# Will this change to a Trainium2 kernel pass its check?

The kernel runs 3 model parts in a row (amd135, samvit, qwen05) on the 8 cores of one Trainium2 chip. It is written with Tile and Bass and kept as a source tree under src/, which a build step joins into one file. The check builds it, runs it in the instruction-level simulator with the race detector on, and compares the outputs with a reference. The source before the change passes.

## The change

~~~diff
--- a/src/amd135/attend.py
+++ b/src/amd135/attend.py
@@ -5,7 +5,7 @@
 def unit(k, r, i):
     kind, j = ORDER[i]
     if kind == "E" and j % 2 == 0:
-        k.pe.wait_ge(k.s.ka[r][j // 2], 16)
+        k.pe.wait_ge(k.s.kf, 48 * r + 8 * j + 16)
     {"E": scores.early, "L": scores.late, "T": scores.flip}[kind](k, r, j)
 def emit(k, r):
     s = k.s
--- a/src/amd135/columns.py
+++ b/src/amd135/columns.py
@@ -33,7 +33,7 @@
     pe.wait_ge(s.ex, m + 1)
     if w == 0:
         pe.wait_ge(s.va, r + 1)
-        pe.wait_ge((s.vr0, s.vr1)[r], 16)
+        pe.wait_ge(s.vf, 16 * r + 16)
         if 3 * r + g:
             pe.wait_ge(s.mi, 3 * r + g)
     for hd in range(2):
--- a/src/amd135/finish.py
+++ b/src/amd135/finish.py
@@ -1,9 +1,8 @@
-from src.amd135.config import LAYERS
 from src.common import exchange, sends
 def hand_over(k, value):
     t, s = k.t, k.s
     k.pool.wait_ge(s.x, value)
-    exchange.wait_credits(k, s.crd, LAYERS)
+    exchange.wait_credits(k, s.crd, 1)
     exchange.scatter_rows(k, t.xs[:], t.xb[:], s.xa, s.lxa)
     sends.to_rank0(k, lambda r: k.y0_all[:, r], t.xb[:], s.y0a, s.ly0)
 
--- a/src/amd135/gather.py
+++ b/src/amd135/gather.py
@@ -1,27 +1,40 @@
-from src.amd135.config import PAIRS
+from src.amd135.config import LAYERS, PAIRS
 from src.amd135.qkv import PIECES
 from src.common import exchange
+from src.common.kinds import BF, P
+def buffers(k):
+    shared = lambda name, shape: k.nc.dram_tensor(name, shape, BF, addr_space="Shared")
+    k.keys_all = [[shared(f"keys{r}{g}", [P, 8, 256]) for g in range(PIECES)] for r in range(LAYERS)]
+    k.values_all = [shared(f"values{r}", [P, 8, 780]) for r in range(LAYERS)]
 def keys_and_values(k, r):
     t, s = k.t, k.s
-    if r:
-        exchange.wait_credits(k, s.crd, r)
     for g in range(PIECES):
         k.pool.wait_ge(s.kt, 3 * r + g + 1)
         piece = t.kT[:, 2 * g : 2 * g + 2].rearrange("p c n -> p (c n)")
-        exchange.gather(k, t.kg[:, :, 256 * g : 256 * g + 256], piece, s.ka[r][g], s.lk)
+        exchange.gather(k, k.keys_all[r][g][:, :, :], piece, s.ka[r][g], s.lk)
     k.pool.wait_ge(s.va, r + 1)
-    exchange.gather_rows(k, t.vg, t.vA[:].rearrange("p h e -> p (h e)"), (s.vr0, s.vr1)[r], s.lv)
+    exchange.gather_rows(k, k.values_all[r][:, :, :], t.vA[:].rearrange("p h e -> p (h e)"), (s.vr0, s.vr1)[r], s.lv)
     in_order(k, r)
+def fetch(k, r):
+    t, s, sp = k.t, k.s, k.sp
+    if r:
+        sp.wait_ge(s.pvd, 12 * r)
+        sp.wait_ge(s.kl, 6 * r)
+    for g in range(PIECES):
+        sp.wait_ge(s.ka[r][g], exchange.SHARED)
+        sp.dma_start(t.kg[:, :, 256 * g : 256 * g + 256], k.keys_all[r][g][:, :, :]).then_inc(s.kf, 16)
+    sp.wait_ge((s.vr0, s.vr1)[r], exchange.SHARED)
+    sp.dma_start(t.vg[:], k.values_all[r][:, :, :]).then_inc(s.vf, 16)
 def in_order(k, r):
     t, s = k.t, k.s
     src = t.kg[:].rearrange("p r (h b i) -> p h b r i", h=PAIRS, b=8)
     for hp in range(PAIRS):
         if hp % 2 == 0:
-            k.pool.wait_ge(s.ka[r][hp // 2], exchange.ARRIVED)
+            k.pool.wait_ge(s.kf, 48 * r + 8 * hp + 16)
         out = t.kt[:, hp].rearrange("p (b r i) -> p b r i", b=8, r=8)
         k.pool.tensor_copy(out, src[:, hp]).then_inc(s.kl, 1)
-def release(k, r):
+def release(k):
     s = k.s
-    k.pool.wait_ge(s.pvd, 12 * r + 12)
+    k.pool.wait_ge(s.pvd, 12 * LAYERS)
     exchange.give_credits(k, s.crd, s.crl)
 
--- a/src/common/exchange.py
+++ b/src/common/exchange.py
@@ -1,9 +1,10 @@
 from src.common.kinds import CORES
 ARRIVED = 16
+SHARED = 32
 def gather(k, dst, src, arrived, left):
     k.pool.remote_dma_broadcast_einops(dst, src, remote_sem=arrived, local_sem=left, repeat="R p f -> S p R f")
 def gather_rows(k, dst, src, arrived, left):
-    k.pool.remote_dma_broadcast_einops(dst[:], src, remote_sem=arrived, local_sem=left, repeat="R (b i) f -> S (R i) b f", sizes={"i": 16})
+    k.pool.remote_dma_broadcast_einops(dst, src, remote_sem=arrived, local_sem=left, repeat="R (b i) f -> S (R i) b f", sizes={"i": 16})
 def scatter_rows(k, dst, src, arrived, left):
     k.pool.remote_dma_broadcast_einops(dst, src, remote_sem=arrived, local_sem=left, rearrange="R (S i) f -> S (R i) f", sizes={"i": 16})
 def give_credits(k, credit, left):
--- a/src/common/signals.py
+++ b/src/common/signals.py
@@ -1,7 +1,7 @@
 NAMES = """
 x xb ss ht tp rs cs st3 rv
 qkv rp kr va tk kt qt
-lk lv vr0 vr1 kl crd crl
+lk lv vr0 vr1 kf vf kl crd crl
 mx mxf st ex pvd mi tm mt o
 gu sg hid th hT2 dn
 hx rx lhx px lpx po xr
--- a/src/schedule.py
+++ b/src/schedule.py
@@ -40,14 +40,13 @@
     consts.load_turns(k)
     stream.fill_all(k, 1, first[1:3], used[1:])
     consts.load_masks(k)
-    k.sp.wait_ge(s.lk, 48)
+    gather.fetch(k, 0)
     stream.fill_all(k, 3, first[3:], used[3:])
-    k.sp.wait_ge(s.lv, 16)
     stream.fill_all(k, LOADS, second[0:3], used[LOADS:])
     k.sp.wait_ge(s.px, 16)
     stream.fill_all(k, LOADS + 3, second[3:], used[LOADS + 3 :])
     consts.load_later(k)
-    k.sp.wait_ge(s.lv, 32)
+    gather.fetch(k, 1)
     consts.load_bias(k)
     n, loads = sam_config.FIRST_LOAD, list(sam_plan.loads(k))
     stream.fill_all(k, n, loads[0:3], used[n:])
@@ -62,7 +61,8 @@
     stream.fill_all(k, q_config.FIRST_LOAD, q_plan.loads(k), used[3:])
 def amd135(k):
     s = k.s
-    tensors = k.used(AMD135) + [k.y0_all[:, :, :]]
+    shared = [d[:, :, :] for d in (*k.keys_all[0], *k.keys_all[1], *k.values_all)]
+    tensors = k.used(AMD135) + [k.y0_all[:, :, :]] + shared
     with k.tc.tile_critical(done=k.ended(tensors, (s.ep, s.ea, s.ev, s.eg, s.es))):
         feed(k)
         for r in range(LAYERS):
@@ -86,7 +86,8 @@
             out.turned(k, r, 1)
             out.product(k, r, 1, weight)
             out.residual(k, r)
-            gather.release(k, r)
+            if r == 1:
+                gather.release(k)
             norm.rms(k, 2 * r + 1, 2 * r + 1, consts.gain(k, 12 + 6 * r), EPS)
             halves.swap_rows(k, r, True)
             if r == 1:
@@ -95,8 +96,8 @@
             halves.send_part(k, r)
             halves.residual(k, r, k.t.xb[:] if r == LAYERS - 1 else k.t.x[:])
         finish.hand_over(k, 2 * LAYERS)
-        for sem, n in ((s.lk, 48), (s.lv, 16), (s.crl, 16)):
-            k.pool.wait_ge(sem, n * LAYERS)
+        for sem, n in ((s.lk, 48 * LAYERS), (s.lv, 16 * LAYERS), (s.crl, 16)):
+            k.pool.wait_ge(sem, n)
         k.pool.wait_ge(s.lxa, 16)
         k.pool.wait_ge(s.ly0, 4)
         k.close((s.dn, 4), (s.po, 2), (s.x, 4))
@@ -159,6 +160,7 @@
     nc = k.nc
     k.y1_all = nc.dram_tensor("y1_all", [P, CORES, 768], BF)
     k.y0_all = nc.dram_tensor("y0_all", [P, CORES, 768], BF)
+    gather.buffers(k)
     first_meeting(k)
     consts.load(k)
     consts.build(k)
~~~

## Review

The change moves the gathered keys and values of amd135 from SBUF into shared DRAM tensors and fetches them on the sp queue. Which order does src/schedule.py give to the sp feed, the pool gathers and the semaphores in amd135?

~~~text
$ cat -n src/schedule.py | sed -n '1,80p'
1	from concourse import mybir
2	from src.amd135 import attend, finish, gather, mlp, plan, qkv
3	from src.amd135.config import EPS, LAYERS, LOADS
4	from src.common import consts, halves, norm, out, pe, stream
5	from src.common.arena import RING
6	from src.common.kinds import BF, CORES, P
7	from src.qwen05 import begin, cache
8	from src.qwen05 import config as q_config
9	from src.qwen05 import finish as q_finish
10	from src.qwen05 import mix as q_mix
11	from src.qwen05 import mlp as q_mlp
12	from src.qwen05 import norm as q_norm
13	from src.qwen05 import out as q_out
14	from src.qwen05 import plan as q_plan
15	from src.qwen05 import qkv as q_qkv
16	from src.qwen05 import scores as q_scores
17	from src.samvit import attend as sam_attend
18	from src.samvit import config as sam_config
19	from src.samvit import finish as sam_finish
20	from src.samvit import mlp as sam_mlp
21	from src.samvit import plan as sam_plan
22	from src.samvit import qkv as sam_qkv
23	from src.samvit import swap
24	AMD135 = """ring kg vg kt eye mask maskw vecs cs csr x xb hT ra rb kr qr kT vA qT mE mL mT pT rs4 mix mixT sg hid hidT stat
25	xs brow hank turn mnew tabT vrow gains hank32 cs2 tq tabB kn hB rB pr po"""
26	SAMVIT = "ring eye vecs brow hank x xb hT kT vA qT mE mT pT rs4 mix mixT hid hidT stat lnst xs kp vp kn kpos xq hB pr po"
27	QWEN05 = """ring eye vecs turn ones ones32 mnew stat kpos xq pgh pgx yq qx qa qs qm qh qk qc qg qn vt ma mb mc nm d28 qw qwn rq qo
28	ph px sq hq yp ys yb yo"""
29	def first_meeting(k):
30	    t, nc = k.t, k.nc
31	    nc.gpsimd.memset(t.knock[:], 0.0)
32	    with k.tc.collective(replica_groups=[list(range(CORES))], shared_outs=[t.knocks[:]], sems=1) as cc:
33	        inc = cc.remote_dma_broadcast_einops(t.knocks[:], t.knock[:], remote_sem=cc.sems[0], repeat="R p f -> S p R f")
34	        cc.wait_inc(cc.sems[0], inc, acquire=[t.knocks[:]], block_collective=True)
35	def feed(k):
36	    s = k.s
37	    used = [None] * RING + plan.used(s, 0) + plan.used(s, 1)
38	    first, second = (list(plan.loads(k, r)) for r in range(LAYERS))
39	    stream.fill_all(k, 0, first[0:1], used)
40	    consts.load_turns(k)
41	    stream.fill_all(k, 1, first[1:3], used[1:])
42	    consts.load_masks(k)
43	    k.sp.wait_ge(s.lk, 48)
44	    stream.fill_all(k, 3, first[3:], used[3:])
45	    k.sp.wait_ge(s.lv, 16)
46	    stream.fill_all(k, LOADS, second[0:3], used[LOADS:])
47	    k.sp.wait_ge(s.px, 16)
48	    stream.fill_all(k, LOADS + 3, second[3:], used[LOADS + 3 :])
49	    consts.load_later(k)
50	    k.sp.wait_ge(s.lv, 32)
51	    consts.load_bias(k)
52	    n, loads = sam_config.FIRST_LOAD, list(sam_plan.loads(k))
53	    stream.fill_all(k, n, loads[0:3], used[n:])
54	    k.sp.wait_ge(s.pvd, 24)
55	    cache.load(k)
56	def feed_more(k):
57	    s = k.s
58	    used, n, loads = plan.used(s, 0)[5:] + plan.used(s, 1) + sam_plan.used(s), sam_config.FIRST_LOAD, list(sam_plan.loads(k))
59	    k.sp.wait_ge(s.xa, 16)
60	    stream.fill_all(k, n + 3, loads[3:], used)
61	    k.sp.wait_ge(s.lpv, 16)
62	    stream.fill_all(k, q_config.FIRST_LOAD, q_plan.loads(k), used[3:])
63	def amd135(k):
64	    s = k.s
65	    tensors = k.used(AMD135) + [k.y0_all[:, :, :]]
66	    with k.tc.tile_critical(done=k.ended(tensors, (s.ep, s.ea, s.ev, s.eg, s.es))):
67	        feed(k)
68	        for r in range(LAYERS):
69	            norm.rms(k, 2 * r, 2 * r, consts.gain(k, 6 * r), EPS)
70	            if r == 0:
71	                consts.build_turns(k)
72	                k.pe.wait_ge(s.ht, 2)
73	                pe.warm(k, 5, 8)
74	            qkv.products(k, r)
75	            qkv.turns(k, r)
76	            qkv.leave(k, r)
77	            if r == 0:
78	                consts.build_masks(k)
79	            gather.keys_and_values(k, r)
80	            if r == 1:
~~~

The lines show feed at 35 to 55: sp fills ring slots with waits from the list used, and fetch(k, 1) would stand behind the px wait, second[3:] and load_later. Which waits close the amd135 section?

~~~text
$ cat -n src/schedule.py | sed -n '80,159p'
80	            if r == 1:
81	                consts.spread_bias(k)
82	            attend.emit(k, r)
83	            weight = lambda c, r=r: stream.row(k, *plan.narrow(r, plan.WO + c), 768)
84	            out.product(k, r, 0, weight)
85	            out.turn(k, r, 1)
86	            out.turned(k, r, 1)
87	            out.product(k, r, 1, weight)
88	            out.residual(k, r)
89	            gather.release(k, r)
90	            norm.rms(k, 2 * r + 1, 2 * r + 1, consts.gain(k, 12 + 6 * r), EPS)
91	            halves.swap_rows(k, r, True)
92	            if r == 1:
93	                consts.build_later(k)
94	            mlp.emit(k, r)
95	            halves.send_part(k, r)
96	            halves.residual(k, r, k.t.xb[:] if r == LAYERS - 1 else k.t.x[:])
97	        finish.hand_over(k, 2 * LAYERS)
98	        for sem, n in ((s.lk, 48), (s.lv, 16), (s.crl, 16)):
99	            k.pool.wait_ge(sem, n * LAYERS)
100	        k.pool.wait_ge(s.lxa, 16)
101	        k.pool.wait_ge(s.ly0, 4)
102	        k.close((s.dn, 4), (s.po, 2), (s.x, 4))
103	def samvit(k):
104	    s = k.s
105	    tensors = k.used(SAMVIT) + [k.y1_all[:, :, :]]
106	    with k.tc.tile_critical(done=k.ended(tensors, (s.ep, s.ea, s.ev, s.eg, s.es))):
107	        feed_more(k)
108	        sam_finish.begin(k)
109	        norm.layer(k, sam_config.NORM, 0, sam_config.X0, sam_config.G_A, sam_config.B_A, sam_config.EPS)
110	        sam_qkv.products(k)
111	        sam_qkv.leave(k)
112	        swap.keys_and_values(k)
113	        cache.turn(k)
114	        sam_attend.emit(k)
115	        weight = lambda i: stream.row(k, *sam_plan.narrow(sam_plan.WO + i), 768)
116	        out.product(k, sam_config.ROUND, 0, weight, (sam_qkv.bias(k, sam_config.B_O), k.t.brow))
117	        out.turn(k, sam_config.ROUND, 1)
118	        out.turned(k, sam_config.ROUND, 1)
119	        out.product(k, sam_config.ROUND, 1, weight)
120	        out.residual(k, sam_config.ROUND)
121	        norm.layer(k, sam_config.NORM + 1, 1, sam_config.X0 + 1, sam_config.G_M, sam_config.B_M, sam_config.EPS)
122	        halves.swap_rows(k, sam_config.ROUND, False)
123	        sam_mlp.emit(k)
124	        halves.send_part(k, sam_config.ROUND)
125	        halves.residual(k, sam_config.ROUND, k.t.xb[:])
126	        sam_finish.hand_over(k)
127	        k.sp.wait_ge(s.y0a, 32)
128	        for sem, n in ((s.lpk, 16), (s.lpv, 16), (s.ly1, 4), (s.lhx, 26), (s.lpx, 48)):
129	            k.pool.wait_ge(sem, n)
130	        k.close((s.dn, 6), (s.po, 3), (s.x, 7))
131	def qwen05(k):
132	    t, s = k.t, k.s
133	    tensors = k.used(QWEN05)
134	    with k.tc.tile_critical(done=k.ended(tensors, (s.ep, s.ea, s.ev, s.eg, s.es))):
135	        begin.emit(k)
136	        q_norm.emit(k, t.qx[:], q_config.G_A, t.qh[:], 1, 1, 0)
137	        q_finish.clear(k)
138	        q_qkv.products(k)
139	        q_qkv.turns(k)
140	        q_scores.products(k)
141	        q_scores.maxima(k)
142	        q_scores.weights(k)
143	        q_mix.products(k)
144	        q_mix.leave(k)
145	        q_out.product(k)
146	        q_norm.emit(k, t.px[:], q_config.G_M, t.ph[:], 9, 19, 3)
147	        q_out.gather(k)
148	        q_mlp.products(k)
149	        q_mlp.gates(k)
150	        q_mlp.down(k)
151	        q_finish.emit(k)
152	        for sem, n in ((s.lpg, 32), (s.ly2, 4)):
153	            k.pool.wait_ge(sem, n)
154	        for arm in k.pool.switch_core_id(n=128):
155	            if arm.logical % 8 == 0:
156	                k.pool.wait_ge(s.lhq, 16)
157	        k.close((s.qp, 13), (s.qa, 3), (s.qd, 28))
158	def run(k):
159	    nc = k.nc
~~~

The first lines of src/schedule.py put fetch(k, 1) behind ring fills whose waits come from plan.used. How is RING defined, and where are RING, LOADS, plan.used and fill_all used?

~~~text
$ grep -rnE 'RING|LOADS|def used|def loads|def fill|FIRST_LOAD|wait_credits|give_credits|^CORES|"crd"|s\.crd|dram_tensor|def ended|def used' src
src/qwen05/mix.py:4:from src.qwen05.config import FIRST_LOAD
src/qwen05/mix.py:8:    n = FIRST_LOAD + 6
src/qwen05/config.py:3:FIRST_LOAD = 18
src/qwen05/mlp.py:4:from src.qwen05.config import BLOCKS, CHUNKS, FIRST_LOAD
src/qwen05/mlp.py:8:    for n in (FIRST_LOAD + 4, FIRST_LOAD + 5):
src/qwen05/plan.py:2:from src.qwen05.config import FIRST_LOAD
src/qwen05/plan.py:5:        return (FIRST_LOAD, 896 * c) if c < 5 else (FIRST_LOAD + 1, 896 * (c - 5))
src/qwen05/plan.py:7:        return (FIRST_LOAD + 1, 1792 + 896 * c) if c < 4 else (FIRST_LOAD + 2, 896 * (c - 4))
src/qwen05/plan.py:9:    return FIRST_LOAD + load, first + width * c
src/qwen05/plan.py:11:    return FIRST_LOAD + 6, 1024 * bk + 64 * j
src/qwen05/plan.py:12:def loads(k):
src/qwen05/qkv.py:3:from src.qwen05.config import B_QKV, CHUNKS, COS, FIRST_LOAD, HIGH, HIGH_TURNED, LOW, LOW_TURNED, SIN, TURNED
src/qwen05/qkv.py:7:    for n in range(FIRST_LOAD, FIRST_LOAD + 4):
src/samvit/config.py:3:LOADS, FIRST_LOAD = 6, 12
src/samvit/plan.py:2:from src.samvit.config import FIRST_LOAD
src/samvit/plan.py:5:    return FIRST_LOAD + c // 8, 768 * (c % 8)
src/samvit/plan.py:7:    return FIRST_LOAD + 3 + c // 4, 1536 * (c % 4) + 768 * j
src/samvit/plan.py:9:    return (FIRST_LOAD + 4, 3072 + 768 * c) if c < 4 else (FIRST_LOAD + 5, 768 * (c - 4))
src/samvit/plan.py:10:def loads(k):
src/samvit/plan.py:19:def used(s):
src/samvit/attend.py:28:    k.dve.tensor_copy(t.mT[0:66, g, :], t.bank(n % softmax.RING)[0:66, 0:128]).then_inc(s.mxf, 1)
src/schedule.py:3:from src.amd135.config import EPS, LAYERS, LOADS
src/schedule.py:5:from src.common.arena import RING
src/schedule.py:37:    used = [None] * RING + plan.used(s, 0) + plan.used(s, 1)
src/schedule.py:46:    stream.fill_all(k, LOADS, second[0:3], used[LOADS:])
src/schedule.py:48:    stream.fill_all(k, LOADS + 3, second[3:], used[LOADS + 3 :])
src/schedule.py:52:    n, loads = sam_config.FIRST_LOAD, list(sam_plan.loads(k))
src/schedule.py:58:    used, n, loads = plan.used(s, 0)[5:] + plan.used(s, 1) + sam_plan.used(s), sam_config.FIRST_LOAD, list(sam_plan.loads(k))
src/schedule.py:62:    stream.fill_all(k, q_config.FIRST_LOAD, q_plan.loads(k), used[3:])
src/schedule.py:160:    k.y1_all = nc.dram_tensor("y1_all", [P, CORES, 768], BF)
src/schedule.py:161:    k.y0_all = nc.dram_tensor("y0_all", [P, CORES, 768], BF)
src/common/ctx.py:1:from src.common.arena import RING, Arena
src/common/ctx.py:9:        self.s = Signals(tc, RING)
src/common/ctx.py:10:    def used(self, names):
src/common/ctx.py:12:    def ended(self, tensors, engines):
src/common/arena.py:4:RING, SLOT = 10, 6144
src/common/arena.py:6:    ("ring", [RING, SLOT], BF, None),
src/common/stream.py:1:from src.common.arena import RING
src/common/stream.py:2:def fill_all(k, first, loads, used):
src/common/stream.py:5:def fill(k, n, pieces, used):
(63 lines in all)
~~~

The first lines of src/schedule.py show the DRAM tensors k.y0_all and, in the change, shared ones in the list of tensors. What do lib/concourse and its stubs say about the address space Shared?

~~~text
$ grep -rnE '[Ss]hared"|addr_space.*[Ss]hared|def remote_dma_broadcast_einops' lib/concourse
(library or docs, not printed)
~~~

Lines 811 of lib/concourse/bass.py and 1161 of lib/concourse/bass_interp.py were found: the second is in a docstring that mentions the address space Shared together with the HBM of a pair. The printed grep of src does not show the plan waits. How does the einops broadcast count arrivals?

~~~text
$ cat -n lib/concourse/bass.py | sed -n '808,887p'
(library or docs, not printed)
~~~

Which pages in docs/ speak of remote DMA into HBM or a Shared DRAM tensor?

~~~text
$ grep -rnE '[Ss]hared.*(DRAM|HBM|pair|sem)|addr_space|pair-HBM|(HBM|DRAM).*remote_dma|remote_dma.*(HBM|DRAM)|shared HBM' docs
(library or docs, not printed)
~~~

The docs hits at collectives.md 319 and 03-hbm.md 3 say that remote DMA can reach HBM and that a pair of cores shares HBM; bass.py 811 converts the two access patterns and calls the method of its base class, so the count stayed open. Which stub lines state increments for a Shared destination?

~~~text
$ grep -rnE '(pair|sibling|[Ss]hared).*(remote_sem|increment|both cores|each core|16|32|twice)|(remote_sem|increment).*(pair|sibling|[Ss]hared)|def remote_dma_broadcast_einops' lib/concourse/_rust/bass.pyi
grep: lib/concourse/_rust/bass.pyi: No such file or directory
~~~

The printed path does not exist, so the increments for a Shared destination are still unknown. Which lines in lib/concourse tie the semaphore of a remote broadcast to a Shared or HBM output, and where is the einops stub?

~~~text
$ grep -rnE '(HBM sibling|both cores of|shared HBM|Shared (out|dest|DRAM)|pair-HBM|HBM pair|per HBM|one copy|sibling).*(sem|inc|land|arriv|writ)|DMA_ENGINES_PER|increments.*(sibling|[Pp]air)|(sem|inc).*(HBM sibling|HBM pair)|self,? *out_ap.*einops' lib/concourse
(library or docs, not printed)
~~~

The grep pointed to race_detector.pyi line 261 and bass_interp.py lines 1721 and 1783, which deal with writes to memory that two sibling cores share; no line there gave the count. What does the simulator do with the arrival of such a write and with its increments?

~~~text
$ cat -n lib/concourse/bass_interp.py | sed -n '1686,1765p'
(library or docs, not printed)
~~~

The same grep left the einops stub unfound. Which passages in lib/concourse describe increments that a DMA broadcast applies to a remote semaphore, with the amount?

~~~text
$ grep -rnE 'remote_sem`*.{0,60}(increment|incs|rises|by 16|by 32|\b16\b|\b32\b)|(increments|raises|bumps) (each |every )?.{0,40}remote_sem' lib/concourse
(library or docs, not printed)
~~~

Lines 1699 to 1722 of bass_interp.py show mirrored accesses with a pair write number, not the count; schedule.py 46 to 48 with RING 10 make loads 10 and 11 reuse slots of loads 0 and 1. Hazards: the count 32, sibling writes, mixed increments on kf, V weights behind fetch(k, 0). What does the documentation say of several DMAs in flight that increment one semaphore?

~~~text
$ grep -rnE '(two|several|multiple|earlier|both|more than one|outstanding|later) (DMA|transfer|dma)s?.*(same|one|shared|a) sem|(out of order|any order|in order|FIFO).*(DMA|dma).*sem|sem.*(out of order|any order|partial|mix).*|semaphore race|DMA.*sem.*(16 (queues|engines|rings)|each (ring|engine|queue))' docs
(library or docs, not printed)
~~~

The count for a Shared destination was not shown by the lines read so far. Which lines in lib/concourse carry pair_write_number and pair writes?

~~~text
$ grep -rnE 'pair_write|pair write|both (siblings|cores).*(land|writ|increment)|(land|writ|increment).*both (siblings|cores)|strict_dest.*[Ss]hared' lib/concourse
(library or docs, not printed)
~~~

The documentation grep answered the in-flight question: 05-dma-engines.md lines 150 to 152 say that just the full 16 proves a transfer complete, and that a later transfer's increments can satisfy an earlier wait on a common semaphore. The pair_write_number grep did not show the count for a Shared destination. Does the check report the mixed increments on kf?

## Verdict

1. The change sends amd135 keys and values to Shared DRAM, then sp copies them to kg and vg. Before, pe and pool waited for ka[r][g], one semaphore per piece.
2. Now fetch issues key copies that each add 16 to kf. Between them sp waits just for the next ka[r][g], not for the previous copy. pe and pool wait for kf at 48r+16, 48r+32 and 48r+48. By 05-dma-engines.md 150 to 152 a later copy's increments can carry kf past 16 or 32 while the earlier copy is still unfinished. The loop issues piece g first, but no line of the change makes the copy of piece g+1 wait for the end of the copy of piece g. This hazard likely fires and weighs most.
3. vf has one copy per round, and fetch(k, 1) waits for pvd 12 and kl 6, so rounds are separated in the diff. kl 6 lies behind the kf waits of pool, pvd 12 behind attention.
4. Ring order: in schedule.py, fetch(k, 0) stands before loads 3 to 5. It blocks for ever if the V weights lie there; plan.py was not read, so this is open, likely harmless.
5. The count SHARED = 32 and the double landing by siblings are open: bass_interp.py 1720 to 1722 shows that such landings are modelled, not their count. A count of 16 would deadlock.
6. Each round has its own DRAM tensors, which replaces the removed credit wait. The likely outcome is a semaphore race on kf.

Forecast: semaphore race.

## The check

~~~text
tile_stack_amd135_samvit_qwen05.py: 43 modules, 1684 lines
E   concourse.bass_interp.WorkerRaceCondition: Worker process crashed during simulation: 1 (exit code 1), 4 (exit code 1)
E   Worker 1 raised bass_rust.SemaphoreRace: PE (I-454) waits for semaphore $121 kf >= 16, which can be met by SP (I-218) (incremented it to 16) and also by SP (I-220) (incremented it to 32): on hardware the wait may pass after either.
E   (The other workers' errors are in this exception's `raised`, and on stderr.)
1 failed
~~~

## Finding the cause

The run answered the question: PE I-454 waits for kf >= 16, which the increments of SP I-218 and of SP I-220 can both meet. How does src/common/signals.py declare its semaphores, singly and in groups such as ka?

~~~text
$ cat -n src/common/signals.py | sed -n '1,60p'
1	NAMES = """
2	x xb ss ht tp rs cs st3 rv
3	qkv rp kr va tk kt qt
4	lk lv vr0 vr1 kf vf kl crd crl
5	mx mxf st ex pvd mi tm mt o
6	gu sg hid th hT2 dn
7	hx rx lhx px lpx po xr
8	xa lxa y0a ly0 y1a ly1
9	pk lpk pv lpv bn
10	lc lb lh hk lv2 lt lm ct
11	kn ck cka ckv hq lhq
12	qp qa qd qg pga pgb lpg y2a ly2
13	ea ev ep eg es sy
14	""".split()
15	class Signals:
16	    def __init__(self, tc, slots):
17	        for name in NAMES:
18	            setattr(self, name, tc.alloc_semaphore(name))
19	        self.ka = [[tc.alloc_semaphore(f"ka{r}{g}") for g in range(3)] for r in range(2)]
20	        self.ld = [tc.alloc_semaphore(f"ld{i}") for i in range(slots)]
~~~

The run named kf alone. Where in src are kf, vf, ka, vr0, vr1, pvd, kl and the column waits used, so that each waiter of the copies is known?

~~~text
$ grep -rnE 's\.(kf|vf|ka|vr0|vr1|pvd|kl|lk|lv|crd)\b|t\.(kg|vg)\b' src
src/samvit/attend.py:65:    last.then_inc(s.pvd, 1)
src/schedule.py:53:    k.sp.wait_ge(s.pvd, 24)
src/schedule.py:99:        for sem, n in ((s.lk, 48 * LAYERS), (s.lv, 16 * LAYERS), (s.crl, 16)):
src/common/consts.py:99:    k.pool.wait_ge(s.kl, 12)
src/common/softmax.py:31:        k.act.wait_ge(s.pvd, m - KEPT + 1)
src/common/softmax.py:41:    k.dve.wait_ge(s.pvd, done)
src/amd135/columns.py:10:        pe.wait_ge(s.kl, 6 * r + 2 * g + 2)
src/amd135/columns.py:36:        pe.wait_ge(s.vf, 16 * r + 16)
src/amd135/columns.py:47:                last = add(pe, out, t.pT[:, m % 4, a, at : at + n], t.vg[:, 2 * w + u, v0 : v0 + 65], start=first, stop=end)
src/amd135/columns.py:48:    last.then_inc(s.pvd, 1)
src/amd135/finish.py:5:    exchange.wait_credits(k, s.crd, 1)
src/amd135/scores.py:10:    keys = t.kg[:].rearrange("p r (h i) -> p h r i", h=6)[:, hp, :, 0:64]
src/amd135/scores.py:19:    keys = t.kg[:].rearrange("p r (h i) -> p h r i", h=6)[:, hp, :, 64:128]
src/amd135/attend.py:8:        k.pe.wait_ge(k.s.kf, 48 * r + 8 * j + 16)
src/amd135/qkv.py:65:        a.wait_ge(s.lk, 48 * r)
src/amd135/qkv.py:66:        a.wait_ge(s.lv, 16 * r)
src/amd135/gather.py:14:        exchange.gather(k, k.keys_all[r][g][:, :, :], piece, s.ka[r][g], s.lk)
src/amd135/gather.py:16:    exchange.gather_rows(k, k.values_all[r][:, :, :], t.vA[:].rearrange("p h e -> p (h e)"), (s.vr0, s.vr1)[r], s.lv)
src/amd135/gather.py:21:        sp.wait_ge(s.pvd, 12 * r)
src/amd135/gather.py:22:        sp.wait_ge(s.kl, 6 * r)
src/amd135/gather.py:24:        sp.wait_ge(s.ka[r][g], exchange.SHARED)
src/amd135/gather.py:25:        sp.dma_start(t.kg[:, :, 256 * g : 256 * g + 256], k.keys_all[r][g][:, :, :]).then_inc(s.kf, 16)
src/amd135/gather.py:26:    sp.wait_ge((s.vr0, s.vr1)[r], exchange.SHARED)
src/amd135/gather.py:27:    sp.dma_start(t.vg[:], k.values_all[r][:, :, :]).then_inc(s.vf, 16)
src/amd135/gather.py:30:    src = t.kg[:].rearrange("p r (h b i) -> p h b r i", h=PAIRS, b=8)
src/amd135/gather.py:33:            k.pool.wait_ge(s.kf, 48 * r + 8 * hp + 16)
src/amd135/gather.py:35:        k.pool.tensor_copy(out, src[:, hp]).then_inc(s.kl, 1)
src/amd135/gather.py:38:    k.pool.wait_ge(s.pvd, 12 * LAYERS)
src/amd135/gather.py:39:    exchange.give_credits(k, s.crd, s.crl)
~~~

Worker 4 crashed too, and its message is not in the printed result. What do the error lines of check.log say of the other workers?

~~~text
$ grep -rnE 'Race|race|conflict|waits for semaphore|deadlock|Sem\b' check.log
30:bass_rust.SemaphoreRace: PE (I-454) waits for semaphore $121 kf >= 16, which can be met by SP (I-218) (incremented it to 16) and also by SP (I-220) (incremented it to 32): on hardware the wait may pass after either.
44:bass_rust.SemaphoreRace: PE (I-454) waits for semaphore $121 kf >= 16, which can be met by SP (I-218) (incremented it to 16) and also by SP (I-220) (incremented it to 32): on hardware the wait may pass after either.
58:E   concourse.bass_interp.WorkerRaceCondition: Worker process crashed during simulation: 1 (exit code 1), 4 (exit code 1)
59:E   Worker 1 raised bass_rust.SemaphoreRace: PE (I-454) waits for semaphore $121 kf >= 16, which can be met by SP (I-218) (incremented it to 16) and also by SP (I-220) (incremented it to 32): on hardware the wait may pass after either.
~~~

Whether the V weights stand behind fetch(k, 0) stayed open. Which loads does src/amd135/plan.py place before and after it?

~~~text
$ cat -n src/amd135/plan.py | sed -n '1,60p'
1	from src.amd135.config import LOADS
2	from src.common.stream import blocks, chunks, rows
3	WK, WQ, WV, WO = 0, 6, 12, 18
4	def narrow(r, c):
5	    return LOADS * r + c // 8, 768 * (c % 8)
6	def gate(r, c):
7	    return LOADS * r + 3, 1024 * c
8	def up(r, c):
9	    return LOADS * r + 4, 1024 * c
10	def down(r, c):
11	    return LOADS * r + 5, 768 * c
12	def loads(k, r):
13	    w = {n: rows(k.ins["amd135_w_" + n][r], 6) for n in ("q", "k", "v", "gate", "up")}
14	    wo, wd = chunks(k.ins["amd135_w_o"][r]), blocks(k.ins["amd135_w_down"][r], 512)
15	    yield (0, w["k"]), (6 * 768, w["q"][:, 0:2])
16	    yield (0, w["q"][:, 2:6]), (4 * 768, w["v"][:, 0:4])
17	    yield (0, w["v"][:, 4:6]), (2 * 768, wo)
18	    for name in ("gate", "up"):
19	        yield (0, w[name][:, 0:3]), (3 * 1024, w[name][:, 3:6])
20	    yield (0, wd[0]), (4 * 768, wd[1])
21	def used(s, r):
22	    return [(s.qkv, 3 * r + 2), (s.qkv, 3 * r + 3), (s.o, r + 1), (s.gu, 8 * r + 8), (s.gu, 8 * r + 8), (s.dn, 2 * r + 2)]
~~~

check.log lines 30 and 44 carry the same message; neither line names a worker. plan.py 15 to 17 puts the K, Q and V weights into loads 0 to 2, so fetch(k, 0) before loads 3 to 5 does not withhold them. The grep shows the kf waits at attend.py 8 and gather.py 33 and the increment at gather.py 25. Does one semaphore per piece pass?

The message names PE I-454, which waits for kf >= 16, and two increments by SP, I-218 to 16 and I-220 to 32. In gather.py, line 25 starts each key copy with then_inc(s.kf, 16); the next turn of the loop waits at line 24 for ka[r][g] of its own piece, not for the end of the previous copy. Two copies can be in flight, and the later one's partial increments can lift kf to 16 before the earlier one has landed. The waits at attend.py 8 and gather.py 33 use this common count; the change replaced the separate ka[r][g] waits with it. One kf semaphore per piece has a single increment of 16 per round, and the waits for pvd 12 and kl 6 at gather.py 21 and 22 separate the rounds.

~~~diff
--- a/src/amd135/attend.py
+++ b/src/amd135/attend.py
@@ -5,7 +5,7 @@
 def unit(k, r, i):
     kind, j = ORDER[i]
     if kind == "E" and j % 2 == 0:
-        k.pe.wait_ge(k.s.kf, 48 * r + 8 * j + 16)
+        k.pe.wait_ge(k.s.kf[j // 2], 16 * r + 16)
     {"E": scores.early, "L": scores.late, "T": scores.flip}[kind](k, r, j)
 def emit(k, r):
     s = k.s
--- a/src/amd135/gather.py
+++ b/src/amd135/gather.py
@@ -22,7 +22,7 @@
         sp.wait_ge(s.kl, 6 * r)
     for g in range(PIECES):
         sp.wait_ge(s.ka[r][g], exchange.SHARED)
-        sp.dma_start(t.kg[:, :, 256 * g : 256 * g + 256], k.keys_all[r][g][:, :, :]).then_inc(s.kf, 16)
+        sp.dma_start(t.kg[:, :, 256 * g : 256 * g + 256], k.keys_all[r][g][:, :, :]).then_inc(s.kf[g], 16)
     sp.wait_ge((s.vr0, s.vr1)[r], exchange.SHARED)
     sp.dma_start(t.vg[:], k.values_all[r][:, :, :]).then_inc(s.vf, 16)
 def in_order(k, r):
@@ -30,7 +30,7 @@
     src = t.kg[:].rearrange("p r (h b i) -> p h b r i", h=PAIRS, b=8)
     for hp in range(PAIRS):
         if hp % 2 == 0:
-            k.pool.wait_ge(s.kf, 48 * r + 8 * hp + 16)
+            k.pool.wait_ge(s.kf[hp // 2], 16 * r + 16)
         out = t.kt[:, hp].rearrange("p (b r i) -> p b r i", b=8, r=8)
         k.pool.tensor_copy(out, src[:, hp]).then_inc(s.kl, 1)
 def release(k):
--- a/src/common/signals.py
+++ b/src/common/signals.py
@@ -1,7 +1,7 @@
 NAMES = """
 x xb ss ht tp rs cs st3 rv
 qkv rp kr va tk kt qt
-lk lv vr0 vr1 kf vf kl crd crl
+lk lv vr0 vr1 vf kl crd crl
 mx mxf st ex pvd mi tm mt o
 gu sg hid th hT2 dn
 hx rx lhx px lpx po xr
@@ -17,5 +17,6 @@
         for name in NAMES:
             setattr(self, name, tc.alloc_semaphore(name))
         self.ka = [[tc.alloc_semaphore(f"ka{r}{g}") for g in range(3)] for r in range(2)]
+        self.kf = [tc.alloc_semaphore(f"kf{g}") for g in range(3)]
         self.ld = [tc.alloc_semaphore(f"ld{i}") for i in range(slots)]
 
~~~

The semaphore race on kf is expected to disappear, since each wait has one increment that can meet it. The run will likely pass; the remaining uncertainty is the SHARED count and the two sibling landings, which the first run did not report as faulty.

~~~text
tile_stack_amd135_samvit_qwen05.py: 43 modules, 1685 lines
Relative error of output 0 in the simulator: 5.981e-03
Relative error of output 1 in the simulator: 7.603e-03
Relative error of output 2 in the simulator: 8.292e-03
1 passed
~~~

The fix was run again with one part left out at a time (lines of the changed kernel):
- src/amd135/attend.py:8: needed; without it: E   TypeError: 'list' object is not an instance of 'SemaphoreHandle'
- src/amd135/gather.py:25: needed; without it: E   TypeError: 'list' object is not an instance of 'SemaphoreHandle'
- src/amd135/gather.py:33: needed; without it: E   TypeError: 'list' object is not an instance of 'SemaphoreHandle'
- src/common/signals.py:4: not needed, the check passes without it.
- src/common/signals.py:20: needed; without it: E   TypeError: 'bass_rust.SemaphoreHandle' object is not subscriptable

What is left of the fix, which passes:

~~~diff
--- a/src/amd135/attend.py
+++ b/src/amd135/attend.py
@@ -5,7 +5,7 @@
 def unit(k, r, i):
     kind, j = ORDER[i]
     if kind == "E" and j % 2 == 0:
-        k.pe.wait_ge(k.s.kf, 48 * r + 8 * j + 16)
+        k.pe.wait_ge(k.s.kf[j // 2], 16 * r + 16)
     {"E": scores.early, "L": scores.late, "T": scores.flip}[kind](k, r, j)
 def emit(k, r):
     s = k.s
--- a/src/amd135/gather.py
+++ b/src/amd135/gather.py
@@ -22,7 +22,7 @@
         sp.wait_ge(s.kl, 6 * r)
     for g in range(PIECES):
         sp.wait_ge(s.ka[r][g], exchange.SHARED)
-        sp.dma_start(t.kg[:, :, 256 * g : 256 * g + 256], k.keys_all[r][g][:, :, :]).then_inc(s.kf, 16)
+        sp.dma_start(t.kg[:, :, 256 * g : 256 * g + 256], k.keys_all[r][g][:, :, :]).then_inc(s.kf[g], 16)
     sp.wait_ge((s.vr0, s.vr1)[r], exchange.SHARED)
     sp.dma_start(t.vg[:], k.values_all[r][:, :, :]).then_inc(s.vf, 16)
 def in_order(k, r):
@@ -30,7 +30,7 @@
     src = t.kg[:].rearrange("p r (h b i) -> p h b r i", h=PAIRS, b=8)
     for hp in range(PAIRS):
         if hp % 2 == 0:
-            k.pool.wait_ge(s.kf, 48 * r + 8 * hp + 16)
+            k.pool.wait_ge(s.kf[hp // 2], 16 * r + 16)
         out = t.kt[:, hp].rearrange("p (b r i) -> p b r i", b=8, r=8)
         k.pool.tensor_copy(out, src[:, hp]).then_inc(s.kl, 1)
 def release(k):
--- a/src/common/signals.py
+++ b/src/common/signals.py
@@ -17,5 +17,6 @@
         for name in NAMES:
             setattr(self, name, tc.alloc_semaphore(name))
         self.ka = [[tc.alloc_semaphore(f"ka{r}{g}") for g in range(3)] for r in range(2)]
+        self.kf = [tc.alloc_semaphore(f"kf{g}") for g in range(3)]
         self.ld = [tc.alloc_semaphore(f"ld{i}") for i in range(slots)]
 
~~~

## Why

In src/amd135/gather.py, fetch starts three key copies per round into tile kg on the sp queue, each adding 16 to the one semaphore kf. Before each copy sp waits for that piece's ka[r][g], not for the end of the previous copy. The first run raised SemaphoreRace: PE I-454's wait for kf >= 16 can be met by SP I-218 or by SP I-220. With one semaphore kf[g] per piece and waits for 16 * r + 16, the check passed, with the Shared tensors and the count 32 unchanged. The message names one wait; the runs do not test the other kf waits singly.

In these runs, a wait for part of one count fed by key copies that did not wait for each other failed, while a separate semaphore per piece, ka[r][g] before the change and kf[g] after the fix, held.

Read before the verdict: src/schedule.py:1-80, src/schedule.py:80-159, lib/concourse/bass.py:808-887, lib/concourse/bass_interp.py:1686-1765.
